# Will this change to a Trainium2 kernel pass its check?

The kernel runs 3 model parts in a row (sana, mpt1b, qwenmoe) on the 8 cores of one Trainium2 chip. It is written with Tile and Bass and kept as a source tree under src/, which a build step joins into one file. The check builds it, runs it in the instruction-level simulator with the race detector on, and compares the outputs with a reference. The source before the change passes.

## The change

~~~diff
--- /dev/null
+++ b/src/common/acts.py
@@ -0,0 +1,5 @@
+LOG_EXP = "natural_log_exp_and_others"
+GELU = "gelu_apprx_tanh_and_others"
+def use(k, tables):
+    k.nc.scalar.preload_act_table_set(tables)
+
--- a/src/qwenmoe/plan.py
+++ b/src/qwenmoe/plan.py
@@ -19,9 +19,9 @@
     "q.rot": ("c", 12288, (TOKENS, 4, 2, 64), F32),
     "q.qb": ("c", 14336, (TOKENS, COLS), BF),
     "q.qm": ("c", 14848, (P, 2, TOKENS, TOKENS), BF),
-    "q.sc": ("b", 0, (TOKENS, 2, EXTRA), F32),
-    "q.p": ("b", 2080, (TOKENS, 2, EXTRA), F32),
-    "q.pb": ("b", 4160, (TOKENS, 2, PAST), BF),
+    "q.sc": ("a", 12288, (TOKENS, 2, EXTRA), F32),
+    "q.p": ("a", 14368, (TOKENS, 2, EXTRA), F32),
+    "q.pb": ("a", 16448, (TOKENS, 2, PAST), BF),
     "q.pm": ("b", 5184, (P, 4, TOKENS, TOKENS), BF),
     "q.mx": ("b", 7232, (TOKENS, COLS), BF),
     "q.mixO": ("b", 7744, (P, 32), BF),
--- a/src/qwenmoe/project.py
+++ b/src/qwenmoe/project.py
@@ -1,3 +1,4 @@
+from src.common.exchange import arrival
 from src.common.kit import ACT, ALU, BF, P
 from src.common.norm import inverse_root
 from src.common.pe import chain, flip
@@ -11,10 +12,12 @@
     for name in ("cos", "sin"):
         source = i["qwenmoe_" + name][:, :].to_broadcast([TOKENS, 64])
         nc.scalar.dma_start(out=b["q." + name][:], in_=source).then_inc(k.sem("q.angles"), 16)
+    nc.sync.wait_ge(k.sem("red_v"), 2)
     nc.sync.dma_start(out=b["q.res"][:], in_=b["m.ys"][1:ROWS:2, 0, :]).then_inc(k.sem("q.res"), 16)
 def norm(k):
     nc, b, a = k.nc, k.buf, k.sem("rms_a")
     rows = b["m.y1"][0:ROWS, 0].rearrange("p r c -> p (r c)")
+    nc.scalar.wait_ge(arrival(k, "y1", 0), 16)
     nc.scalar.activation(b["q.z"][:], rows, ACT.Square, accum_out=b["q.ss"][:]).then_inc(a, 1)
     nc.scalar.wait_ge(a, 1)
     inverse_root(nc, b["q.root"][:], b["q.ln"][:], b["q.ss"][:], b["eps"][0:ROWS, EPS : EPS + 1], a, 1, scale=1.0 / DIM)
--- a/src/sana/ln_in.py
+++ b/src/sana/ln_in.py
@@ -1,4 +1,5 @@
 from src.common import ln_rows
+from src.common.arena import SIDE
 from src.common.kit import P
 from src.sana.config import B_A, DIM, G_A, LN_IN
 NORM = ln_rows.RowNorm("ln", 448, 0, LN_IN, (range(0, 6), range(6, 12), range(12, 18)), DIM, G_A, B_A)
@@ -11,5 +12,8 @@
 def normalize(k, t):
     ln_rows.normalize(k, NORM, t, k.buf["x"][:, t, :], k.buf["x"][:, t, :])
 def turn(k, t):
+    if t == 0:
+        for engine in (k.nc.scalar, k.nc.vector):
+            engine.wait_ge(k.free[SIDE], 1)
     ln_rows.turn(k, NORM, t, k.buf["x"][:, t, :], k.buf["h"][:, t])
 
--- a/src/sana/project.py
+++ b/src/sana/project.py
@@ -3,19 +3,20 @@
 from src.common.kit import ACT, BF, P
 from src.common.pe import chain, flip
 from src.common.stream import filled
-from src.sana.config import B_K, B_Q, B_V, BROW_PARTS, F_QUERY, GROUPS, HEAD_COLS, KV, QUERY
+from src.sana.config import B_K, B_O, B_Q, B_V, BROW_PARTS, COLS, F_QUERY, GROUPS, HEAD_COLS, KV, QUERY
 from src.sana.ln_in import NORM
 from src.sana.plan import HEAD_PARTS
-def load_rows(k, head0):
-    i, row = k.ins, k.buf["brow"]
-    at = 0
+def load_head_rows(k, head0):
+    row, at = k.buf["brow"], 0
     for name in ("sana_b_q", "sana_b_k", "sana_b_v"):
-        source = i[name][bass.ds(head0, HEAD_COLS)].unsqueeze(0)
-        k.nc.scalar.dma_start(out=row[0:1, at : at + HEAD_COLS], in_=source).then_inc(k.sem("brow"), 16)
+        source = k.ins[name][bass.ds(head0, HEAD_COLS)].unsqueeze(0)
+        k.nc.sync.dma_start(out=row[0:1, at : at + HEAD_COLS], in_=source).then_inc(k.sem("brow"), 16)
         at += HEAD_COLS
+def load_column_rows(k):
+    row, at = k.buf["brow"], B_O
     for name in ("sana_b_o", "sana_b_mup", "sana_b_mdown"):
-        k.nc.scalar.dma_start(out=row[0:1, at : at + 280], in_=i[name][:].unsqueeze(0)).then_inc(k.sem("brow"), 16)
-        at += 280
+        k.nc.scalar.dma_start(out=row[0:1, at : at + COLS], in_=k.ins[name][:].unsqueeze(0)).then_inc(k.sem("brow"), 16)
+        at += COLS
 def _pairs(k, t, weight, bias):
     h, w, b = k.buf["h"], k.buf[weight], k.buf
     pairs = [(h[:, t, c, :], w[:, c, :]) for c in range(17)]
--- a/src/schedule.py
+++ b/src/schedule.py
@@ -1,5 +1,5 @@
 from contextlib import ExitStack
-from src.common import consts, exchange, stream
+from src.common import acts, consts, exchange, stream
 from src.common.arena import open_arena, place
 from src.common.kit import Kit, P
 from src.mpt1b import alibi, attend, qkv
@@ -31,18 +31,15 @@
         place(k, m_plan.BUFFERS)
         place(k, q_plan.EARLY_BUFFERS)
         core = k.nc.sync.partition_id()
-        first = plan.loads(k, plan.first_column(k.nc.sync, core))
+        head0 = plan.first_column(k.nc.sync, core)
+        first = plan.loads(k, head0)
         m_first, m_ups = m_plan.loads(k)
         m_downs = m_plan.down_loads(k, (mpt.QKV[2], mpt.QKV[2], mpt.QKV[2] + 1, mpt.OUT[2]))
         q_early, q_loads = q_plan.early_loads(k), q_plan.loads(k)
         stream.place_loads(k, [*first, *m_first, *q_early, *m_ups, *m_downs])
         rows = [t[:] for t in (*k.buf.values(), *k.bank)]
-        place(k, m_plan.MLP_BUFFERS)
-        stream.place_loads(k, q_loads)
-        kept = ["m.h2T", "m.x1", *m_plan.MLP_BUFFERS, *(load[0] for load in (*m_ups, *m_downs, *q_loads))]
-        mlp = [t[:] for t in (*map(k.buf.get, kept), *k.bank[0:4])]
         with tc.tile_critical(name="rows", done={(k.sem("done.rows"), 1): rows}):
-            sana_loads(k, first, core)
+            sana_loads(k, first, core, head0)
             stream.issue(k, [*m_first, *q_early, *m_ups])
             sana(k)
             mpt_attention(k, core)
@@ -50,44 +47,55 @@
             k.nc.gpsimd.nop().then_inc(k.sem("done.rows"), 1)
         for t in range(4):
             k.nc.sync.dma_start(out=outs[0][t * P : (t + 1) * P, :], in_=k.buf["y0"][:, t].rearrange("p r c -> p (r c)"))
+        place(k, m_plan.MLP_BUFFERS)
+        place(k, q_plan.BUFFERS)
+        stream.place_loads(k, q_loads)
+        q_used = [*q_plan.BUFFERS, *(load[0] for load in (*q_early, *q_loads))]
+        kept = ["m.h2T", "m.x1", *m_plan.MLP_BUFFERS, *(load[0] for load in (*m_ups, *m_downs)), "ident", "ones", "cols", "eps", "q.delta", *q_used]
+        late = {n for n in q_used if n in ("q.mx", "q.mixO", "q.mixT", "q.ys", "q.y2", "q.pm")}
+        mlp = [t[:] for t in (*(k.buf[n] for n in kept if n not in late), *k.bank[0:6])]
         with tc.tile_critical(name="mlp", done={(k.sem("done.mlp"), 1): mlp}):
             stream.issue(k, q_loads)
             mpt_mlp(k)
             k.nc.gpsimd.nop().then_inc(k.sem("done.mlp"), 1)
         for t in range(3):
             k.nc.sync.dma_start(out=outs[1][t * P : (t + 1) * P, :], in_=k.buf["m.y1"][:, t].rearrange("p r c -> p (r c)"))
-        place(k, q_plan.BUFFERS)
-        kept = ["ident", "ones", "cols", "eps", "q.delta", "m.y1", "m.ys", *q_plan.BUFFERS, *(load[0] for load in (*q_early, *q_loads))]
-        decode = [t[:] for t in (*map(k.buf.get, kept), *k.bank[0:7])]
+        kept = ["ident", "q.delta", "q.pb", "q.pn", "q.v", "q.res", "q.V0", "q.V1", "q.wo", *late]
+        decode = [t[:] for t in (*map(k.buf.get, kept), *(k.bank[n] for n in (1, 2, 4, 6)))]
         with tc.tile_critical(name="decode", done={(k.sem("done.decode"), 1): decode}):
             qwen(k)
             k.nc.gpsimd.nop().then_inc(k.sem("done.decode"), 1)
         k.nc.sync.dma_start(out=outs[2][:, :], in_=k.buf["q.y2"][:].rearrange("t r c -> t (r c)"))
-def sana_loads(k, loads, core):
+def sana_loads(k, loads, core, head0):
     exchange.open_doors(k)
-    consts.load(k)
-    for t in range(4):
-        ln_in.load(k, t)
-        if t < 2:
-            stream.issue(k, loads[t : t + 1])
+    ln_in.load(k, 0)
+    project.load_head_rows(k, head0)
+    stream.issue(k, loads[0:1])
+    ln_in.load(k, 1)
+    stream.issue(k, loads[1:2])
+    ln_in.load(k, 2)
+    ln_in.load(k, 3)
     stream.issue(k, loads[2:3])
     out.load(k, core)
     stream.issue(k, loads[3:6])
-    project.load_rows(k, plan.first_column(k.nc.scalar, k.nc.scalar.partition_id()))
+    consts.load(k)
+    project.load_column_rows(k)
     alibi.load(k)
     keys.load(k)
 def sana(k):
+    acts.use(k, acts.LOG_EXP)
     state.clear(k)
     ln_mid.clear(k)
     up.clear(k)
-    consts.turn_vectors(k)
     ln_in.measure(k, 0)
     ln_in.normalize(k, 0)
     ln_in.measure(k, 1)
+    consts.turn_vectors(k)
+    ln_in.turn(k, 0)
     for t in range(4):
-        ln_in.turn(k, t)
         if t < 3:
             ln_in.normalize(k, t + 1)
+            ln_in.turn(k, t + 1)
         if t < 2:
             ln_in.measure(k, t + 2)
         project.keys_values(k, t)
@@ -118,11 +126,13 @@
     for t in range(1, 4):
         ln_mid.normalize(k, t)
         ln_mid.turn(k, t)
+    acts.use(k, acts.GELU)
     for t in range(4):
         up.step(k, t)
         if t:
             up.turn(k, t - 1)
     up.turn(k, 3)
+    acts.use(k, acts.LOG_EXP)
     for i in range(4):
         down.step(k, i)
 def mpt_attention(k, core):
@@ -130,11 +140,12 @@
         m_ln_in.keep_residual(k, i, core)
     m_ln_in.measure(k, 0)
     m_ln_in.normalize(k, 0)
+    m_ln_in.turn(k, 0)
     for i in range(3):
-        m_ln_in.turn(k, i)
         if i < 2:
             m_ln_in.measure(k, i + 1)
             m_ln_in.normalize(k, i + 1)
+            m_ln_in.turn(k, i + 1)
         qkv.step(k, i)
         if i:
             attend.score(k, i - 1)
@@ -159,24 +170,26 @@
         k.nc.gpsimd.wait_ge(exchange.arrival(k, "y0", t), 16)
     k.nc.gpsimd.wait_ge(k.sem("sent"), 16 * (SANA_SENDS + MPT_SENDS))
 def mpt_mlp(k):
+    acts.use(k, acts.GELU)
     for j in range(8):
         m_up.step(k, j)
-    for i in range(2):
-        m_down.step(k, i)
+    acts.use(k, acts.LOG_EXP)
+    q_project.load(k)
+    m_down.step(k, 0)
+    m_down.step(k, 1)
     m_down.reduce(k, 0)
     m_down.step(k, 2)
+    q_project.norm(k)
     m_down.reduce(k, 1)
+    q_project.project(k)
     m_down.reduce(k, 2)
+    q_project.rotate(k)
+    q_attend.score(k)
+    q_attend.soften(k)
     for i in range(3):
         k.nc.gpsimd.wait_ge(exchange.arrival(k, "y1", i), 16)
     k.nc.gpsimd.wait_ge(k.sem("sent"), 16 * (SANA_SENDS + MPT_SENDS + TAIL_SENDS))
 def qwen(k):
-    q_project.load(k)
-    q_project.norm(k)
-    q_project.project(k)
-    q_project.rotate(k)
-    q_attend.score(k)
-    q_attend.soften(k)
     q_attend.mix(k)
     q_attend.send(k)
     q_out.step(k)
~~~

## Review

The diff moves q.sc, q.p and q.pb to arena a, moves the qwen front half into the mlp block, and reorders loads. Which lines of src/schedule.py stand before the change, and in what order do the blocks place and issue their memory?

~~~text
$ cat -n src/schedule.py | sed -n '1,80p'
1	from contextlib import ExitStack
2	from src.common import consts, exchange, stream
3	from src.common.arena import open_arena, place
4	from src.common.kit import Kit, P
5	from src.mpt1b import alibi, attend, qkv
6	from src.mpt1b import config as mpt
7	from src.mpt1b import down as m_down
8	from src.mpt1b import ln_in as m_ln_in
9	from src.mpt1b import ln_mid as m_ln_mid
10	from src.mpt1b import out as m_out
11	from src.mpt1b import plan as m_plan
12	from src.mpt1b import up as m_up
13	from src.qwenmoe import attend as q_attend
14	from src.qwenmoe import keys
15	from src.qwenmoe import out as q_out
16	from src.qwenmoe import plan as q_plan
17	from src.qwenmoe import project as q_project
18	from src.sana import down, ln_in, ln_mid, mix, out, plan, project, state, up
19	SANA_SENDS = 1 + 4 * 8
20	MPT_SENDS = 3 * 3
21	TAIL_SENDS = 3 * 2 + 1
22	def run(tc, ins, outs):
23	    with ExitStack() as stack:
24	        k = Kit(tc, ins, outs)
25	        open_arena(stack, k)
26	        consts.tables(k)
27	        alibi.table(k)
28	        keys.table(k)
29	        place(k, consts.BUFFERS)
30	        place(k, plan.BUFFERS)
31	        place(k, m_plan.BUFFERS)
32	        place(k, q_plan.EARLY_BUFFERS)
33	        core = k.nc.sync.partition_id()
34	        first = plan.loads(k, plan.first_column(k.nc.sync, core))
35	        m_first, m_ups = m_plan.loads(k)
36	        m_downs = m_plan.down_loads(k, (mpt.QKV[2], mpt.QKV[2], mpt.QKV[2] + 1, mpt.OUT[2]))
37	        q_early, q_loads = q_plan.early_loads(k), q_plan.loads(k)
38	        stream.place_loads(k, [*first, *m_first, *q_early, *m_ups, *m_downs])
39	        rows = [t[:] for t in (*k.buf.values(), *k.bank)]
40	        place(k, m_plan.MLP_BUFFERS)
41	        stream.place_loads(k, q_loads)
42	        kept = ["m.h2T", "m.x1", *m_plan.MLP_BUFFERS, *(load[0] for load in (*m_ups, *m_downs, *q_loads))]
43	        mlp = [t[:] for t in (*map(k.buf.get, kept), *k.bank[0:4])]
44	        with tc.tile_critical(name="rows", done={(k.sem("done.rows"), 1): rows}):
45	            sana_loads(k, first, core)
46	            stream.issue(k, [*m_first, *q_early, *m_ups])
47	            sana(k)
48	            mpt_attention(k, core)
49	            stream.issue(k, m_downs)
50	            k.nc.gpsimd.nop().then_inc(k.sem("done.rows"), 1)
51	        for t in range(4):
52	            k.nc.sync.dma_start(out=outs[0][t * P : (t + 1) * P, :], in_=k.buf["y0"][:, t].rearrange("p r c -> p (r c)"))
53	        with tc.tile_critical(name="mlp", done={(k.sem("done.mlp"), 1): mlp}):
54	            stream.issue(k, q_loads)
55	            mpt_mlp(k)
56	            k.nc.gpsimd.nop().then_inc(k.sem("done.mlp"), 1)
57	        for t in range(3):
58	            k.nc.sync.dma_start(out=outs[1][t * P : (t + 1) * P, :], in_=k.buf["m.y1"][:, t].rearrange("p r c -> p (r c)"))
59	        place(k, q_plan.BUFFERS)
60	        kept = ["ident", "ones", "cols", "eps", "q.delta", "m.y1", "m.ys", *q_plan.BUFFERS, *(load[0] for load in (*q_early, *q_loads))]
61	        decode = [t[:] for t in (*map(k.buf.get, kept), *k.bank[0:7])]
62	        with tc.tile_critical(name="decode", done={(k.sem("done.decode"), 1): decode}):
63	            qwen(k)
64	            k.nc.gpsimd.nop().then_inc(k.sem("done.decode"), 1)
65	        k.nc.sync.dma_start(out=outs[2][:, :], in_=k.buf["q.y2"][:].rearrange("t r c -> t (r c)"))
66	def sana_loads(k, loads, core):
67	    exchange.open_doors(k)
68	    consts.load(k)
69	    for t in range(4):
70	        ln_in.load(k, t)
71	        if t < 2:
72	            stream.issue(k, loads[t : t + 1])
73	    stream.issue(k, loads[2:3])
74	    out.load(k, core)
75	    stream.issue(k, loads[3:6])
76	    project.load_rows(k, plan.first_column(k.nc.scalar, k.nc.scalar.partition_id()))
77	    alibi.load(k)
78	    keys.load(k)
79	def sana(k):
80	    state.clear(k)
~~~

The schedule lines did not show any byte offsets. Which buffers does src/qwenmoe/plan.py place in arenas a, b and c, and at which offsets?

~~~text
$ cat -n src/qwenmoe/plan.py | sed -n '1,80p'
1	from src.common.kit import BF, F32, P
2	from src.mpt1b import config as mpt
3	from src.qwenmoe.config import CHUNKS, COLS, EXTRA, PAST, ROWS, TOKENS
4	from src.sana.config import KV
5	CORE = ("core_a", "core_b", "hbm")
6	SHARDS = {
7	    "qwenmoe_w_q": (None, CORE), "qwenmoe_w_k": (None, CORE), "qwenmoe_w_v": (None, CORE), "qwenmoe_w_o": (None, CORE),
8	    "qwenmoe_b_q": (CORE,), "qwenmoe_b_k": (CORE,), "qwenmoe_b_v": (CORE,),
9	    "qwenmoe_k_past": (None, CORE, None, None), "qwenmoe_v_past": (None, CORE, None, None),
10	}
11	EARLY_BUFFERS = {"q.delta": ("keep", 17504, (P, TOKENS, TOKENS), BF)}
12	BUFFERS = {
13	    "q.z": ("c", 0, (ROWS, 2048), BF),
14	    "q.h": ("c", 4096, (P, CHUNKS, ROWS), BF),
15	    "q.qk": ("c", 5120, (TOKENS, 4, 2, 64), F32),
16	    "q.v": ("c", 7168, (TOKENS, COLS), F32),
17	    "q.c": ("c", 8192, (TOKENS, 4, 2, 64), F32),
18	    "q.s": ("c", 10240, (TOKENS, 4, 2, 64), F32),
19	    "q.rot": ("c", 12288, (TOKENS, 4, 2, 64), F32),
20	    "q.qb": ("c", 14336, (TOKENS, COLS), BF),
21	    "q.qm": ("c", 14848, (P, 2, TOKENS, TOKENS), BF),
22	    "q.sc": ("b", 0, (TOKENS, 2, EXTRA), F32),
23	    "q.p": ("b", 2080, (TOKENS, 2, EXTRA), F32),
24	    "q.pb": ("b", 4160, (TOKENS, 2, PAST), BF),
25	    "q.pm": ("b", 5184, (P, 4, TOKENS, TOKENS), BF),
26	    "q.mx": ("b", 7232, (TOKENS, COLS), BF),
27	    "q.mixO": ("b", 7744, (P, 32), BF),
28	    "q.mixT": ("b", 7808, (P, 8, 32), BF),
29	    "q.ys": ("b", 8320, (TOKENS, COLS), BF),
30	    "q.y2": ("b", 8832, (TOKENS, 8, COLS), BF),
31	    "q.res": ("b", 12928, (TOKENS, COLS), BF),
32	    "q.prod": ("b", 16000, (TOKENS, 2, 128), F32),
33	    "q.ss": ("b", 13952, (ROWS, 1), F32),
34	    "q.ln": ("b", 13984, (ROWS, 1), F32),
35	    "q.root": ("b", 14016, (ROWS, 1), F32),
36	    "q.top": ("b", 14048, (TOKENS, 2), F32),
37	    "q.sum": ("b", 14080, (TOKENS, 2), F32),
38	    "q.inv": ("b", 14112, (TOKENS, 2), F32),
39	    "q.pn": ("b", 14144, (TOKENS, 2), F32),
40	    "q.brow": ("b", 14208, (1, 3 * COLS), BF),
41	    "q.cos": ("b", 15744, (TOKENS, 64), BF),
42	    "q.sin": ("b", 15872, (TOKENS, 64), BF),
43	}
44	def _chunks(source):
45	    return lambda slot: [(slot[:, :, :], source.rearrange("(c p) n -> p c n", p=P))]
46	def _cache(source):
47	    return lambda slot: [(slot[:, :, :], source.rearrange("b h (p s) e -> p (b h) (s e)", p=P))]
48	def cache_loads(k, which, slots, after):
49	    past = k.ins[f"qwenmoe_{which}_past"]
50	    name = which.upper()
51	    return [(f"q.{name}{j}", slots[j], (16, 256), _cache(past[8 * j : 8 * j + 8]), after[j]) for j in range(2)]
52	def early_loads(k):
53	    return cache_loads(k, "k", (0, 1), (KV + 6, KV + 7))
54	def loads(k):
55	    i, square = k.ins, (CHUNKS, COLS)
56	    projections = [(f"q.w{n}", 2 + j, square, _chunks(i[f"qwenmoe_w_{n}"][:, :]), mpt.UP + 2 * j + 1) for j, n in enumerate("qkvo")]
57	    return projections + cache_loads(k, "v", (6, 7), (mpt.DOWN + 11, mpt.DOWN + 11))
~~~

The schedule lines did not show any byte offsets of the MPT tiles. Which buffers and streamed loads does src/mpt1b/plan.py place, and in which arena does each lie?

~~~text
$ cat -n src/mpt1b/plan.py | sed -n '1,80p'
1	from src.common.kit import BF, F32, P
2	from src.mpt1b.config import CHUNKS, COLS, DIM, TILES
3	from src.sana.config import DOWN, KV, OUT, QUERY, UP
4	CORE = ("core_a", "core_b", "hbm")
5	SHARDS = {
6	    "mpt1b_w_q": (None, CORE), "mpt1b_w_k": (None, CORE), "mpt1b_w_v": (None, CORE), "mpt1b_w_o": (None, CORE),
7	    "mpt1b_g_m": (CORE,), "mpt1b_w_up": (None, CORE), "mpt1b_w_down": (CORE, None), "mpt1b_slope": (CORE,),
8	}
9	BUFFERS = {
10	    "m.h": ("a", 0, (P, TILES, CHUNKS, P), BF),
11	    "m.mixT": ("b", 4608, (P, TILES, CHUNKS, P), BF),
12	    "m.h2T": ("a", 0, (P, TILES, CHUNKS, P), BF),
13	    "m.res": ("keep", 4832, (P, TILES, COLS), BF),
14	    "m.x1": ("keep", 7072, (P, TILES, COLS), F32),
15	    "m.alibi": ("keep", 13120, (P, 2, 384), F32),
16	    "m.slope": ("keep", 16192, (P, 2), BF),
17	    "m.neg": ("keep", 17472, (P, 2), F32),
18	    "mmidst": ("keep", 16224, (P, TILES, 1, 6), F32),
19	    "mmidgot": ("keep", 16320, (P, TILES, 8, 6), F32),
20	    "mlnst": ("keep", 16896, (P, TILES, 4, 6), F32),
21	    "mlnmv": ("keep", 17184, (P, TILES, 2), F32),
22	    "mlntmp": ("keep", 17216, (P, TILES), F32),
23	    "mlnr": ("keep", 17248, (P, TILES), F32),
24	    "mmidmv": ("keep", 17280, (P, TILES, 2), F32),
25	    "mmidtmp": ("keep", 17312, (P, TILES), F32),
26	    "mmidr": ("keep", 17344, (P, TILES), F32),
27	    "m.max": ("keep", 17376, (P, 6), F32),
28	    "m.sum": ("keep", 17408, (P, 6), F32),
29	    "m.inv": ("keep", 17440, (P, 6), F32),
30	    "m.qkT": ("work", 0, (P, 4, TILES * P), BF),
31	    "m.v": ("work", 3072, (P, TILES, COLS), BF),
32	    "m.s": ("work", 4608, (P, 2, 384), F32),
33	    "m.p": ("work", 7680, (P, 2, 384), BF),
34	    "m.pT": ("work", 9216, (P, 2, 384), BF),
35	    "m.mixO": ("work", 10976, (P, TILES, COLS), BF),
36	    "m.zs": ("work", 14048, (P, 2, COLS), BF),
37	    "m.h2O": ("work", 15200, (P, TILES, COLS), BF),
38	    "m.z": ("work", 24736, (P, 2, DIM), BF),
39	    "m.gap": ("work", 24736, (P, 2, 384), F32),
40	    "m.qk": ("work", 32928, (P, 2, 512), BF),
41	}
42	MLP_BUFFERS = {
43	    "m.part": ("b", 0, (P, TILES, DIM), BF),
44	    "m.got": ("work", 24736, (P, 2, 8, COLS), BF),
45	    "m.y1": ("a", 0, (P, TILES, 8, COLS), BF),
46	    "m.ys": ("work", 12512, (P, TILES, COLS), BF),
47	    "m.hidT": ("work", 16736, (P, 8, TILES * P), BF),
48	    "m.total": ("work", 4608, (P, 2, COLS), F32),
49	}
50	def _chunks(source):
51	    return lambda slot: [(slot[:, :, :], source.rearrange("(c p) n -> p c n", p=P))]
52	def loads(k):
53	    i, square = k.ins, (CHUNKS, COLS)
54	    first = [(f"m.w{n}", 6 + j, square, _chunks(i[f"mpt1b_w_{n}"][:, :]), None) for j, n in enumerate("qkvo")]
55	    free = (QUERY + 3, OUT + 3, UP + 3, DOWN + 3)
56	    up = [(f"m.up{j}", 2 + j, square, _chunks(i["mpt1b_w_up"][:, COLS * j : COLS * (j + 1)]), free[j]) for j in range(4)]
57	    return first, up
58	def down_loads(k, last):
59	    w = k.ins["mpt1b_w_down"]
60	    return [(f"m.down{j}", 6 + j, (2, DIM), _chunks(w[COLS * j : COLS * (j + 1), :]), last[j]) for j in range(4)]
61	assert KV == 0
~~~

The schedule lines did not show how a load waits for its slot. Which semaphores do place_loads, issue and filled in src/common/stream.py set and wait for?

~~~text
$ cat -n src/common/stream.py | sed -n '1,80p'
1	from src.common.arena import start_of
2	from src.common.kit import BF, P
3	SLOTS, SLOT_BYTES = 10, 10_368
4	def place_loads(k, loads):
5	    for name, slot, shape, _, _ in loads:
6	        assert slot < SLOTS, name
7	        offset = start_of("ring") + slot * SLOT_BYTES
8	        k.buf[name] = k.nc.alloc_sbuf_tensor_at(name, [P, *shape], BF, offset=offset)
9	def filled(k, name):
10	    return k.sem(f"filled.{name}")
11	def issue(k, loads):
12	    sp = k.nc.sync
13	    for name, _, _, parts, after in loads:
14	        if after is not None:
15	            sp.wait_ge(k.full[after % 4], after // 4 + 1)
16	        for slot_part, source in parts(k.buf[name]):
17	            sp.dma_start(out=slot_part, in_=source).then_inc(filled(k, name), 16)
~~~

With TILES 3 the m.y1 tile likely ends at byte 12288 of arena a, where the moved q.sc starts; the loads with an after value wait on bank counts. What does src/sana/plan.py place in arenas a, b and c, and where does y0 lie?

~~~text
$ cat -n src/sana/plan.py | sed -n '1,80p'
1	import concourse.bass as bass
2	from src.common.kit import BF, F32, P
3	from src.sana.config import BROW, CHUNKS, COLS, DIM, HEAD_COLS, REPEATED, TILES
4	CORE = ("core_a", "core_b", "hbm")
5	SHARDS = {
6	    "sana_w_o": (None, CORE), "sana_b_o": (CORE,), "sana_g_m": (CORE,), "sana_b_m": (CORE,),
7	    "sana_w_mup": (None, CORE), "sana_b_mup": (CORE,), "sana_w_mdown": (None, CORE), "sana_b_mdown": (CORE,),
8	}
9	BUFFERS = {
10	    "x": ("c", 0, (P, TILES, DIM), BF),
11	    "h": ("a", 0, (P, TILES, CHUNKS, P), BF),
12	    "mixT": ("b", 0, (P, TILES, CHUNKS, P), BF),
13	    "h2T": ("a", 0, (P, TILES, CHUNKS, P), BF),
14	    "hidT": ("b", 0, (P, TILES, CHUNKS, P), BF),
15	    "y0": ("c", 0, (P, TILES, 8, COLS), BF),
16	    "brow": ("keep", 1408, (1, BROW), BF),
17	    "xres": ("keep", 4832, (P, TILES, COLS), BF),
18	    "x1": ("keep", 7072, (P, TILES, COLS), F32),
19	    "lnst": ("keep", 11552, (P, TILES, 5, 6), F32),
20	    "lnmv": ("keep", 12032, (P, TILES, 2), F32),
21	    "lntmp": ("keep", 12064, (P, TILES), F32),
22	    "lnr": ("keep", 12096, (P, TILES), F32),
23	    "midst": ("keep", 12128, (P, TILES, 1, 6), F32),
24	    "midgot": ("keep", 12224, (P, TILES, 8, 6), F32),
25	    "midmv": ("keep", 12992, (P, TILES, 2), F32),
26	    "midtmp": ("keep", 13024, (P, TILES), F32),
27	    "midr": ("keep", 13056, (P, TILES), F32),
28	    "kt": ("work", 0, (P, TILES, HEAD_COLS), BF),
29	    "vt": ("work", 2304, (P, TILES, HEAD_COLS), BF),
30	    "qs": ("work", 4608, (P, 2, HEAD_COLS), BF),
31	    "qT": ("work", 5760, (P, 3, TILES * P), BF),
32	    "saug": ("work", 8832, (P, 3, 132), BF),
33	    "den": ("work", 9632, (P, 2, 3, 4), F32),
34	    "rec": ("work", 9728, (P, 2, 3, 4), F32),
35	    "ms": ("work", 9824, (P, 2, HEAD_COLS), BF),
36	    "mixO": ("work", 10976, (P, TILES, 256), BF),
37	    "mixR": ("work", 13024, (32, TILES, P), BF),
38	    "zs": ("work", 14048, (P, 2, HEAD_COLS), BF),
39	    "h2O": ("work", 15200, (P, TILES, 256), BF),
40	    "h2R": ("work", 17248, (32, TILES, P), BF),
41	    "hs": ("work", 18272, (P, 2, HEAD_COLS), BF),
42	    "hidO": ("work", 19424, (P, TILES, 256), BF),
43	    "hidR": ("work", 21472, (32, TILES, P), BF),
44	    "ys": ("work", 22496, (P, TILES, COLS), BF),
45	}
46	def first_column(engine, core):
47	    first = core * HEAD_COLS - ((core + 1) >> 3) * REPEATED
48	    return engine.snap(first.with_bounds(min_val=0, max_val=DIM - HEAD_COLS))
49	def _heads(source, head0):
50	    cols = bass.ds(head0, HEAD_COLS)
51	    return lambda slot: [
52	        (slot[:, 0:17, :], source[0:2176, cols].rearrange("(k p) c -> p k c", p=P)),
53	        (slot[0:64, 17, :], source[2176:DIM, cols]),
54	    ]
55	def _by_core(source, rows):
56	    per = source[0 : rows * (DIM // rows)].rearrange("(r f) c -> r f c", f=rows)
57	    n = DIM // rows
58	    def parts(slot):
59	        out = [(slot[:, g : 2 * n : 2, :], per[:, P * g : P * (g + 1), :].rearrange("r p c -> p r c")) for g in range(2)]
60	        for r in range(7):
61	            rest = source[rows * r + 256 : rows * r + 288, :].rearrange("(h p) c -> p h c", h=2)
62	            out.append((slot[16 * r : 16 * r + 16, 16:18, :], rest))
63	        if rows == COLS:
64	            out.append((slot[112:128, 16, :], source[2216:2232, :]))
65	            out.append((slot[112:120, 17, :], source[2232:2240, :]))
66	        else:
67	            first = 7 * rows - REPEATED
68	            out.append((slot[REPEATED:P, 14, :], source[first + REPEATED : first + P, :]))
69	            out.append((slot[:, 15, :], source[first + P : first + 256, :]))
70	            out.append((slot[112:128, 16:18, :], source[first + 256 : first + 288, :].rearrange("(h p) c -> p h c", h=2)))
71	        return out
72	    return parts
73	def loads(k, head0):
74	    i = k.ins
75	    heads, cols = (CHUNKS, HEAD_COLS), (CHUNKS, COLS)
76	    return [
77	        ("sana.wk", 0, heads, _heads(i["sana_w_k"], head0), None),
78	        ("sana.wv", 1, heads, _heads(i["sana_w_v"], head0), None),
79	        ("sana.wq", 2, heads, _heads(i["sana_w_q"], head0), None),
80	        ("sana.wo", 3, cols, _by_core(i["sana_w_o"], HEAD_COLS), None),
~~~

The ring loads with an after value do wait on full counts of the banks, as stream.py lines 13 to 17 show. Which semaphores, buffers and banks does src/qwenmoe/project.py use before the change, and with which counts?

~~~text
$ cat -n src/qwenmoe/project.py | sed -n '1,80p'
1	from src.common.kit import ACT, ALU, BF, P
2	from src.common.norm import inverse_root
3	from src.common.pe import chain, flip
4	from src.common.stream import filled
5	from src.qwenmoe.config import ANGLE_PARTS, BIAS_PARTS, CHUNKS, COLS, DIM, EPS, G_A, QK, RMS, ROWS, TOKENS, V
6	def load(k):
7	    nc, b, i = k.nc, k.buf, k.ins
8	    for j, name in enumerate("qkv"):
9	        source = i[f"qwenmoe_b_{name}"][:].unsqueeze(0)
10	        nc.scalar.dma_start(out=b["q.brow"][0:1, COLS * j : COLS * (j + 1)], in_=source).then_inc(k.sem("q.brow"), 16)
11	    for name in ("cos", "sin"):
12	        source = i["qwenmoe_" + name][:, :].to_broadcast([TOKENS, 64])
13	        nc.scalar.dma_start(out=b["q." + name][:], in_=source).then_inc(k.sem("q.angles"), 16)
14	    nc.sync.dma_start(out=b["q.res"][:], in_=b["m.ys"][1:ROWS:2, 0, :]).then_inc(k.sem("q.res"), 16)
15	def norm(k):
16	    nc, b, a = k.nc, k.buf, k.sem("rms_a")
17	    rows = b["m.y1"][0:ROWS, 0].rearrange("p r c -> p (r c)")
18	    nc.scalar.activation(b["q.z"][:], rows, ACT.Square, accum_out=b["q.ss"][:]).then_inc(a, 1)
19	    nc.scalar.wait_ge(a, 1)
20	    inverse_root(nc, b["q.root"][:], b["q.ln"][:], b["q.ss"][:], b["eps"][0:ROWS, EPS : EPS + 1], a, 1, scale=1.0 / DIM)
21	    nc.vector.wait_ge(a, 3)
22	    nc.vector.tensor_scalar(b["q.z"][:], rows, b["q.root"][:], None, ALU.mult).then_inc(k.sem("rms_z"), 1)
23	    bank = k.bank[4 + RMS % 3][:].bitcast(BF)
24	    nc.tensor.wait_ge(k.sem("rms_z"), 1)
25	    nc.tensor.wait_ge(k.free[4 + RMS % 3], RMS // 3)
26	    blocks = [b["q.z"][:, P * c : P * (c + 1)] for c in range(CHUNKS)]
27	    flip(nc, bank, blocks, b["ident"], pitch=ROWS).then_inc(k.full[4 + RMS % 3], 1)
28	    nc.vector.wait_ge(k.full[4 + RMS % 3], RMS // 3 + 1)
29	    gain = b["cols"][:, G_A : G_A + CHUNKS].unsqueeze(2).to_broadcast([P, CHUNKS, ROWS])
30	    turned = bank[:, 0 : CHUNKS * ROWS].rearrange("p (c t) -> p c t", c=CHUNKS)
31	    nc.vector.tensor_tensor(b["q.h"][:], turned, gain, op=ALU.mult).then_inc(k.free[4 + RMS % 3], 1)
32	def project(k):
33	    nc, b = k.nc, k.buf
34	    nc.tensor.wait_ge(k.free[4 + RMS % 3], RMS // 3 + 1)
35	    nc.tensor.wait_ge(k.sem("q.brow"), 16 * BIAS_PARTS)
36	    for n, names in ((QK, "qk"), (V, "v")):
37	        nc.tensor.wait_ge(k.free[n % 4], n // 4)
38	        for g, name in enumerate(names):
39	            nc.tensor.wait_ge(filled(k, "q.w" + name), 16)
40	            pairs = [(b["q.h"][:, c, 1:ROWS:2], b["q.w" + name][:, c, :]) for c in range(CHUNKS)]
41	            at = COLS * "qkv".index(name)
42	            pairs.append((b["ones"][0:1, 0:TOKENS], b["q.brow"][0:1, at : at + COLS]))
43	            last = chain(nc, k.bank[n % 4][0:TOKENS, COLS * g : COLS * (g + 1)], pairs)
44	        last.then_inc(k.full[n % 4], 1)
45	    nc.vector.wait_ge(k.full[QK % 4], QK // 4 + 1)
46	    flat = b["q.qk"][:].rearrange("t g s e -> t (g s e)")
47	    nc.vector.tensor_copy(flat, k.bank[QK % 4][0:TOKENS, :]).then_inc(k.free[QK % 4], 1)
48	    nc.scalar.wait_ge(k.full[V % 4], V // 4 + 1)
49	    nc.scalar.copy(b["q.v"][:], k.bank[V % 4][0:TOKENS, 0:COLS]).then_inc(k.free[V % 4], 1)
50	def rotate(k):
51	    nc, b, v = k.nc, k.buf, k.sem("rot_v")
52	    eight = lambda x: b[x][:].rearrange("t g s e -> t (g s) e")
53	    nc.vector.wait_ge(k.sem("q.angles"), 16 * ANGLE_PARTS)
54	    nc.vector.wait_ge(k.free[QK % 4], QK // 4 + 1)
55	    for out, angle in (("q.c", "q.cos"), ("q.s", "q.sin")):
56	        nc.vector.tensor_tensor(eight(out), eight("q.qk"), b[angle][:].unsqueeze(1).to_broadcast([TOKENS, 8, 64]), op=ALU.mult).then_inc(v, 1)
57	    nc.vector.wait_ge(v, 2)
58	    c, s, rot = b["q.c"], b["q.s"], b["q.rot"]
59	    nc.vector.tensor_tensor(rot[:, :, 0, :], c[:, :, 0, :], s[:, :, 1, :], op=ALU.subtract).then_inc(v, 1)
60	    nc.vector.tensor_tensor(rot[:, :, 1, :], c[:, :, 1, :], s[:, :, 0, :], op=ALU.add).then_inc(v, 1)
61	    nc.vector.wait_ge(v, 4)
62	    nc.vector.tensor_copy(b["q.qb"][:], rot[:, 0:2].rearrange("t g s e -> t (g s e)")).then_inc(v, 1)
~~~

The placement files did not show the attention code. Which buffers, banks and semaphores do score, soften and mix in src/qwenmoe/attend.py use?

~~~text
$ cat -n src/qwenmoe/attend.py | sed -n '1,80p'
1	from src.common.exchange import arrival, gather_rows
2	from src.common.kit import ACT, ALU, AX, BF, P
3	from src.common.pe import chain, flip
4	from src.common.stream import filled
5	from src.qwenmoe.config import COLS, F_MIX, F_PROBS, F_QUERY, HEAD, KEYS, MIX, PAST, SCALE, SCORE, TOKENS
6	def score(k):
7	    nc, b, v, m = k.nc, k.buf, k.sem("att_v"), F_QUERY
8	    bank = k.bank[4 + m % 3][:].bitcast(BF)
9	    nc.tensor.wait_ge(k.sem("rot_v"), 5)
10	    nc.tensor.wait_ge(k.free[4 + m % 3], m // 3)
11	    blocks = [b["q.qb"][:, HEAD * h : HEAD * (h + 1)] for h in range(2)]
12	    flip(nc, bank, blocks, b["ident"], pitch=TOKENS).then_inc(k.full[4 + m % 3], 1)
13	    nc.vector.wait_ge(k.sem("delta"), 16)
14	    nc.vector.wait_ge(k.full[4 + m % 3], m // 3 + 1)
15	    queries = bank[:, 0:32].rearrange("p (h b) -> p h b", h=2).unsqueeze(3).to_broadcast([P, 2, TOKENS, TOKENS])
16	    own = b["q.delta"][:].unsqueeze(1).to_broadcast([P, 2, TOKENS, TOKENS])
17	    nc.vector.tensor_tensor(b["q.qm"][:], queries, own, op=ALU.mult).then_inc(k.free[4 + m % 3], 1)
18	    nc.tensor.wait_ge(k.free[4 + m % 3], m // 3 + 1)
19	    for g in range(5, 8):
20	        m = KEYS + g
21	        nc.tensor.wait_ge(k.free[4 + m % 3], m // 3 + 1)
22	    for h in range(2):
23	        n = SCORE + h
24	        nc.tensor.wait_ge(k.free[n % 4], n // 4)
25	        pairs = [(b["q.qm"][:, h, s, :], b[f"q.K{s // 8}"][:, 2 * (s % 8) + h, :]) for s in range(TOKENS)]
26	        chain(nc, k.bank[n % 4][0:TOKENS, 0:PAST], pairs).then_inc(k.full[n % 4], 1)
27	    rot = b["q.rot"][:].rearrange("t g s e -> t g (s e)")
28	    for h in range(2):
29	        new = b["q.sc"][:, h, PAST : PAST + 1]
30	        nc.vector.tensor_tensor_reduce(b["q.prod"][:, h], rot[:, h], rot[:, 2 + h], SCALE, 0.0, ALU.mult, ALU.add, new).then_inc(v, 1)
31	    for h in range(2):
32	        n = SCORE + h
33	        nc.vector.wait_ge(k.full[n % 4], n // 4 + 1)
34	        nc.vector.tensor_scalar(b["q.sc"][:, h, 0:PAST], k.bank[n % 4][0:TOKENS, 0:PAST], SCALE, None, ALU.mult).then_inc(k.free[n % 4], 1)
35	    nc.vector.wait_ge(v, 2)
36	    for n in (SCORE, SCORE + 1):
37	        nc.vector.wait_ge(k.free[n % 4], n // 4 + 1)
38	    nc.vector.tensor_reduce(b["q.top"][:], b["q.sc"][:, :, 0 : PAST + 1], AX.X, ALU.max, negate=True).then_inc(v, 1)
39	def soften(k):
40	    nc, b, v, a = k.nc, k.buf, k.sem("att_v"), k.sem("att_a")
41	    nc.scalar.wait_ge(v, 3)
42	    for h in range(2):
43	        p, s = b["q.p"][:, h, 0 : PAST + 1], b["q.sc"][:, h, 0 : PAST + 1]
44	        nc.scalar.activation(p, s, ACT.Exp, bias=b["q.top"][:, h : h + 1], accum_out=b["q.sum"][:, h : h + 1]).then_inc(a, 1)
45	    nc.vector.wait_ge(a, 2)
46	    nc.vector.reciprocal(b["q.inv"][:], b["q.sum"][:]).then_inc(v, 1)
47	    nc.vector.wait_ge(v, 4)
48	    nc.vector.tensor_tensor(b["q.pn"][:], b["q.p"][:, :, PAST], b["q.inv"][:], op=ALU.mult).then_inc(v, 1)
49	    for h in range(2):
50	        nc.vector.tensor_scalar(b["q.pb"][:, h, :], b["q.p"][:, h, 0:PAST], b["q.inv"][:, h : h + 1], None, ALU.mult).then_inc(v, 1)
51	def mix(k):
52	    nc, b, m, n = k.nc, k.buf, F_PROBS, MIX
53	    bank = k.bank[4 + m % 3][:].bitcast(BF)
54	    nc.tensor.wait_ge(k.sem("att_v"), 7)
55	    nc.tensor.wait_ge(k.free[4 + m % 3], m // 3)
56	    blocks = [b["q.pb"][:, h, P * s : P * (s + 1)] for h in range(2) for s in range(2)]
57	    flip(nc, bank, blocks, b["ident"], pitch=TOKENS).then_inc(k.full[4 + m % 3], 1)
58	    nc.vector.wait_ge(k.full[4 + m % 3], m // 3 + 1)
59	    probs = bank[:, 0:64].rearrange("p (g b) -> p g b", g=4).unsqueeze(3).to_broadcast([P, 4, TOKENS, TOKENS])
60	    own = b["q.delta"][:].unsqueeze(1).to_broadcast([P, 4, TOKENS, TOKENS])
61	    nc.vector.tensor_tensor(b["q.pm"][:], probs, own, op=ALU.mult).then_inc(k.free[4 + m % 3], 1)
62	    nc.tensor.wait_ge(k.free[4 + m % 3], m // 3 + 1)
63	    for j in range(2):
64	        nc.tensor.wait_ge(filled(k, f"q.V{j}"), 16)
65	    nc.tensor.wait_ge(k.free[n % 4], n // 4)
66	    for h in range(2):
67	        pairs = [
68	            (b["q.pm"][:, 2 * h + s, t, :], b[f"q.V{t // 8}"][:, 2 * (t % 8) + h, P * s : P * (s + 1)])
69	            for t in range(TOKENS)
70	            for s in range(2)
71	        ]
72	        last = chain(nc, k.bank[n % 4][0:TOKENS, HEAD * h : HEAD * (h + 1)], pairs)
73	    last.then_inc(k.full[n % 4], 1)
74	    nc.vector.wait_ge(k.free[4 + m % 3], m // 3 + 1)
75	    nc.vector.wait_ge(k.full[n % 4], n // 4 + 1)
76	    for h in range(2):
77	        cols = slice(HEAD * h, HEAD * (h + 1))
78	        last = nc.vector.scalar_tensor_tensor(b["q.mx"][:, cols], b["q.v"][:, cols], b["q.pn"][:, h : h + 1], k.bank[n % 4][0:TOKENS, cols], ALU.mult, ALU.add)
79	    last.then_inc(k.free[n % 4], 1)
80	def send(k):
~~~

The placement of m.part, m.got, m.ys and m.y1 was shown in m_plan. Which engines and semaphores (red_v among them) order the steps and reductions in src/mpt1b/down.py?

~~~text
$ cat -n src/mpt1b/down.py | sed -n '1,80p'
1	from src.common.exchange import arrival, gather_rows, return_credit, scatter_columns
2	from src.common.kit import ALU, AX, P
3	from src.common.pe import chain
4	from src.common.stream import filled
5	from src.mpt1b.config import DOWN, UP
6	def step(k, i):
7	    nc, b = k.nc, k.buf
8	    if i == 0:
9	        for n in range(UP, UP + 8):
10	            nc.tensor.wait_ge(k.free[n % 4], n // 4 + 1)
11	    for c in range(4):
12	        n, cols = DOWN + 4 * i + c, slice(512 * c, 512 * (c + 1))
13	        if i == 0 and c == 0:
14	            for j in range(4):
15	                nc.tensor.wait_ge(filled(k, f"m.down{j}"), 16)
16	        nc.tensor.wait_ge(k.free[n % 4], n // 4)
17	        acc = k.bank[n % 4]
18	        pairs = [(b["m.hidT"][:, r, P * i : P * (i + 1)], b[f"m.down{r // 2}"][:, r % 2, cols]) for r in range(8)]
19	        chain(nc, acc[:, :], pairs).then_inc(k.full[n % 4], 1)
20	        out = b["m.part"][:, i, cols]
21	        if c % 2:
22	            nc.vector.wait_ge(k.full[n % 4], n // 4 + 1)
23	            nc.vector.tensor_copy(out, acc[:, :]).then_inc(k.free[n % 4], 1)
24	        else:
25	            nc.scalar.wait_ge(k.full[n % 4], n // 4 + 1)
26	            nc.scalar.copy(out, acc[:, :]).then_inc(k.free[n % 4], 1)
27	    for n in range(DOWN + 4 * i, DOWN + 4 * i + 4):
28	        nc.gpsimd.wait_ge(k.free[n % 4], n // 4 + 1)
29	    if i == 2:
30	        nc.gpsimd.wait_ge(k.sem("m.credit"), 16)
31	    scatter_columns(k, b["m.got"][:, i % 2], b["m.part"][:, i, :], arrival(k, "mpart", i))
32	def reduce(k, i):
33	    nc, b, v = k.nc, k.buf, k.sem("red_v")
34	    x1 = b["m.x1"][:, i, :]
35	    nc.vector.wait_ge(arrival(k, "mpart", i), 16)
36	    total = b["m.total"][:, i % 2, :]
37	    nc.vector.tensor_reduce(total, b["m.got"][:, i % 2].rearrange("p r f -> p f r"), AX.X, ALU.add).then_inc(v, 1)
38	    nc.vector.wait_ge(v, 2 * i + 1)
39	    nc.vector.tensor_tensor(b["m.ys"][:, i, :], total, x1, op=ALU.add).then_inc(v, 1)
40	    if i == 0:
41	        nc.gpsimd.wait_ge(v, 1)
42	        return_credit(k, "m.credit")
43	    nc.gpsimd.wait_ge(v, 2 * i + 2)
44	    gather_rows(k, b["m.y1"][:, i], b["m.ys"][:, i, :], arrival(k, "y1", i))
~~~

The MPT down steps number their banks from UP and DOWN. Which numbers stand for the MPT sequences and flips in src/mpt1b/config.py?

~~~text
$ cat -n src/mpt1b/config.py | sed -n '1,60p'
1	TILES = 3
2	DIM = 2048
3	CHUNKS = 16
4	COLS = 256
5	HEAD = 128
6	SCALE = 0.088388348
7	MID = 1024
8	QKV, SCORE, ATTEND, OUT = (28, 30, 34), (32, 38, 42), (36, 40, 45), (44, 47, 48)
9	UP, DOWN, ACC_END = 49, 57, 69
10	LN_IN, PROBS, F_MID, FLIP_END = 28, 37, 43, 46
11	TURN, SIDE_END = 2, 5
12	G_A, G_M = 42, 58
~~~

Which banks, waits and buffers does the tail use in src/qwenmoe/out.py?

~~~text
$ cat -n src/qwenmoe/out.py | sed -n '1,30p'
1	from src.common.exchange import arrival, gather_rows
2	from src.common.kit import ALU
3	from src.common.pe import chain
4	from src.common.stream import filled
5	from src.qwenmoe.config import CHUNKS, COLS, OUT, TOKENS
6	def step(k):
7	    nc, b, n = k.nc, k.buf, OUT
8	    nc.tensor.wait_ge(filled(k, "q.wo"), 16)
9	    nc.tensor.wait_ge(arrival(k, "qmix", 0), 16)
10	    nc.tensor.wait_ge(k.free[n % 4], n // 4)
11	    acc = k.bank[n % 4][0:TOKENS, 0:COLS]
12	    mixed = b["q.mixT"][:].rearrange("p r (h t) -> p (r h) t", h=2)
13	    chain(nc, acc, [(mixed[:, c, :], b["q.wo"][:, c, :]) for c in range(CHUNKS)]).then_inc(k.full[n % 4], 1)
14	    nc.vector.wait_ge(k.sem("q.res"), 16)
15	    nc.vector.wait_ge(k.full[n % 4], n // 4 + 1)
16	    nc.vector.tensor_tensor(b["q.ys"][:], acc, b["q.res"][:], op=ALU.add).then_inc(k.free[n % 4], 1)
17	    nc.gpsimd.wait_ge(k.free[n % 4], n // 4 + 1)
18	    gather_rows(k, b["q.y2"][:], b["q.ys"][:], arrival(k, "y2", 0))
19	    nc.gpsimd.wait_ge(arrival(k, "y2", 0), 16)
~~~

The tail reads q.res behind its semaphore. Where does docs/ tell how tile_critical makes engines wait for overlapping tiles?

~~~text
$ grep -rnE tile_critical docs
(library or docs, not printed)
~~~

The grep pointed to docs/trainium-docs/programming-models/02-tile.md lines 118 to 140 for critical sections. What does a section with done= wait for?

~~~text
$ cat -n docs/trainium-docs/programming-models/02-tile.md | sed -n '114,180p'
(library or docs, not printed)
~~~

02-tile.md lines 153 to 154 say that in a section with done= Tile makes a body instruction wait for earlier work on its tensors and, at the section's edges, treats tensors placed on shared bytes under different names as aliases; that closes y0 against q.z. With the lines read so far, does the check accept the changed kernel?

## Verdict

1. The change moves the qwen front part into the mlp section, q.sc, q.p and q.pb to arena a, hoists LayerNorm turns, reorders loads and preloads tables.
2. Memory: m.y1 ends at 3*8*256*2 = 12288, where q.sc starts; q.pb ends at 16448+1024 = 17472, below 18432. m.part ends at b 12288, below q.res at 12928. Tiles over m.part (q.pm to q.y2) stay in decode, behind done.mlp. q.z over y0 waits for the output DMA by Tile's alias rule.
3. Lost waits: norm read m.y1 behind done.mlp; now scalar waits for arrival y1 0 and vector follows through rms_a 3. The q.res DMA waits red_v 2, after m.ys row 0; out.py line 14 waits q.res. Decode waits att_v 7 for q.pb.
4. Queues, the heaviest risk: norm blocks vector before reduce 1, but y1 0 needs reduce 0, already ahead on each core; sync waits red_v after the q.V loads. No cycle.

Forecast: passes.

## The check

~~~text
tile_stack_sana_mpt1b_qwenmoe.py: 40 modules, 1430 lines
Relative error of output 0 in the simulator: 2.832e-03
Relative error of output 1 in the simulator: 4.246e-03
Relative error of output 2 in the simulator: 5.215e-03
1 passed
~~~

## What the pass rests on

The check passed with output 2 off by 5.215e-03. The moved norm no longer reads m.y1 behind done.mlp, and the arrival wait stands in its place. Without that wait, is the scalar read of m.y1 caught?

The scalar wait for arrival y1 0 guards the Square activation in norm, which reads row block 0 of m.y1. Remote gathers from the eight cores write that block. In the old order norm's read of m.y1 stood behind done.mlp, which follows the gpsimd waits for all three y1 arrivals. Now norm runs inside the mlp section, before those gpsimd waits, and Tile adds no waits between the instructions of one section body. Without the wait nothing orders the remote writes with the scalar read, so the race detector should report m.y1.

~~~diff
--- a/src/qwenmoe/project.py
+++ b/src/qwenmoe/project.py
@@ -17,7 +17,6 @@
 def norm(k):
     nc, b, a = k.nc, k.buf, k.sem("rms_a")
     rows = b["m.y1"][0:ROWS, 0].rearrange("p r c -> p (r c)")
-    nc.scalar.wait_ge(arrival(k, "y1", 0), 16)
     nc.scalar.activation(b["q.z"][:], rows, ACT.Square, accum_out=b["q.ss"][:]).then_inc(a, 1)
     nc.scalar.wait_ge(a, 1)
     inverse_root(nc, b["q.root"][:], b["q.ln"][:], b["q.ss"][:], b["eps"][0:ROWS, EPS : EPS + 1], a, 1, scale=1.0 / DIM)
~~~

The build should pass, and the run likely ends with a data race between the scalar Square activation at src/qwenmoe/project.py norm and a remote gather write to m.y1. Less likely, a bad read of old m.h2T bytes comes first.

~~~text
tile_stack_sana_mpt1b_qwenmoe.py: 40 modules, 1429 lines
E   concourse.bass_interp.WorkerFailure: Worker process crashed during simulation: 1 (exit code 1), 2 (exit code 1), 3 (exit code 1), 4 (exit code 1), 5 (exit code 1), 6 (exit code 1), 7 (exit code 1), 8 (exit code 1)
E   Worker 1 raised RuntimeError: Attempt to read data for sbuf tensor timed_kernel/m.y1_2188 (id: 102) accessed memory that's potentially conflicting with
E     - timed_kernel/m.h2T_137 (debug: Some(OpDebugInfo(OpDebugInfoData { op_name: None, tensorizer_id: None, filename: Some("tile_stack_sana_mpt1b_qwenmoe.py"), lineno: Some(297), bass_funcname: Some("common_arena__place"), kernel_name: Some("test_tile_stack_sana_mpt1b_qwenmoe:timed_kernel"), 
E    [len(self.mem_ids) = 141]
E   caused by RuntimeError: in instruction I-2582: OpDebugInfo(OpDebugInfoData { op_name: None, tensorizer_id: None, filename: Some("tile_stack_sana_mpt1b_qwenmoe.py"), lineno: Some(923), bass_funcname: Some("qwenmoe_project__norm"), kernel_name: Some("test_tile_stack_sana_mpt1b_qwenmoe:timed_kernel"), 
E   (The other workers' errors are in this exception's `raised`, and on stderr.)
1 failed
~~~

## Why

In the changed src/schedule.py, norm stands inside the mlp section, ahead of the gpsimd waits for the y1 arrivals. Its scalar wait for arrival y1 0 at 16 precedes the Square activation that reads row block 0 of m.y1. The changed kernel passed with this wait; with that line alone removed, the check failed in norm. No run isolated the other changes.

The forecast for that removal slipped in ranking a data race first: worker 1 raised a bad read of m.y1, potentially conflicting with m.h2T, which is also placed at byte 0 of arena a.

In these kernels, norm's read of m.y1 held behind the y1 0 arrival, whether awaited directly or through done.mlp, and failed with neither ahead of it.

Read before the verdict: src/schedule.py:1-80, src/qwenmoe/plan.py:1-80, src/mpt1b/plan.py:1-80, src/common/stream.py:1-80, src/sana/plan.py:1-80, src/qwenmoe/project.py:1-80, src/qwenmoe/attend.py:1-80, src/mpt1b/down.py:1-80, src/mpt1b/config.py:1-60, src/qwenmoe/out.py:1-30, docs/trainium-docs/programming-models/02-tile.md:114-180.
